# Will this change to a Trainium2 kernel pass its check?

The kernel runs 3 model parts in a row (w2v, aftf, olmo1) on the 8 cores of one Trainium2 chip. It is written with Tile and Bass and kept as a source tree under src/, which a build step joins into one file. The check builds it, runs it in the instruction-level simulator with the race detector on, and compares the outputs with a reference. The source before the change passes.

## The change

~~~diff
--- a/src/aftf/own.py
+++ b/src/aftf/own.py
@@ -16,21 +16,21 @@
         self.z, self.h = space.tile(wide, F32, "aftf_z"), space.tile(wide, BF16, "aftf_h2")
         env.nc.gpsimd.tensor_tensor(self.res[:], x, env.cols["aftf_b_o"].unsqueeze(2).broadcast_to(wide), ALU.add)
         cols = env.cols
-        self.norm = FeatureNorm(env, space, 4, self.z[:], self.zb, EPS, "aftf_fn2", cols["aftf_g_m"])
+        self.norm = FeatureNorm(env, space, 4, self.zb[:], self.zb, EPS, "aftf_fn2", cols["aftf_g_m"])
     def project(self):
-        nc = self.env.nc
-        acc = Accumulators(self.env, (3,), OWN, "aftf_o_ps")
-        first = project(self.env, acc, lambda k: self.w_o[k // 4].view[:, k % 4, :], lambda k: self.own[:, k, :])
-        acc.drain(lambda ps, m: nc.vector.tensor_tensor(self.z[:, m, :], ps, self.res[:, m, :], ALU.add))
-        nc.scalar.copy(self.zb[:], self.z[:])
+        self.acc = Accumulators(self.env, (3,), OWN, "aftf_o_ps")
+        first = project(self.env, self.acc, lambda k: self.w_o[k // 4].view[:, k % 4, :], lambda k: self.own[:, k, :])
+        self._add(self.zb)
         for block in self.w_o:
             block.done()
         return first
+    def _add(self, out):
+        self.acc.drain(lambda ps, m: self.env.nc.vector.tensor_tensor(out[:, m, :], ps, self.res[:, m, :], ALU.add))
     def second_norm(self):
         cols, wide = self.env.cols, [P, KT, OWN]
         load = tables.switch(self.env, tables.LOGEXP)
         self.norm.mean()
-        self.norm.variance(load, then=tables.GELU)
+        self.norm.variance(load, then=tables.GELU, beside=lambda: self._add(self.z))
         self.norm.finish(self.h)
         self.env.nc.gpsimd.tensor_tensor(self.z[:], self.z[:], cols["aftf_b_mdown"].unsqueeze(2).broadcast_to(wide), ALU.add)
 
--- a/src/common/mlp.py
+++ b/src/common/mlp.py
@@ -35,13 +35,13 @@
         (j, i), counter = divmod(t, TILES), self.act_count
         up = self.weights[j][0]
         self.touched += [up, self.h, ps]
-        self.gelus += [ps, hid, self.b_up[0]]
+        self.gelus += [ps, hid, self.b_up]
         wait(nc.tensor, counter, self.gelu_at.get(t - len(self.ups)))
         for k in range(KT):
             w = up[:].rearrange("p (k n) -> p k n", k=KT)[:, k, i * P : (i + 1) * P]
             last = nc.tensor.matmul(ps[:], w, self.act(k), start=k == 0, stop=k == KT - 1)
         wait(nc.scalar, self.pe, self.pe.up(last))
-        self.gelu_at[t] = counter.up(nc.scalar.activation(hid[:], ps[:], ACT.Gelu_apprx_tanh, bias=self.b_up[1][:, t : t + 1]))
+        self.gelu_at[t] = counter.up(nc.scalar.activation(hid[:], ps[:], ACT.Gelu_apprx_tanh, bias=self.b_up[:, t : t + 1]))
     def _down(self, done, t):
         nc, hid, (j, i) = self.env.nc, self.hids[t % len(self.hids)], divmod(t, TILES)
         down = self.weights[j][1]
--- a/src/common/norm.py
+++ b/src/common/norm.py
@@ -60,9 +60,11 @@
         if load is not None:
             keep_behind(self.env, first, load)
         return tables.switch(self.env, then, behind=last) if then else None
-    def variance(self, load=None, then=None):
+    def variance(self, load=None, then=None, beside=None):
         self.spread()
         self.gained()
+        if beside is not None:
+            beside()
         return self.root(load, then)
     def finish(self, out):
         nc, row = self.env.nc, self.rstd[:].unsqueeze(1).broadcast_to([P, KT // len(self.parts), self.n])
--- a/src/olmo1/finish.py
+++ b/src/olmo1/finish.py
@@ -4,8 +4,9 @@
     env.links.scatter([(land, rows[:])], "R t (S c) -> S (R t) c", behind)
     res = space.tile([P, ROW_TILES, OUT], BF16, "olmo_res")
     return res, env.nc.sync.dma_start(res[:], land[0:TOKENS, :].rearrange("(t p) c -> p t c", p=P))
-def send_share(env, land, part, t, behind):
-    env.links.scatter([(land.share[t][:], part[:])], "R p (S c) -> S p R c", behind)
+def send_share(env, land, part, t, behind, half=None):
+    cols = slice(0, OUT) if half is None else slice(half * OUT // 2, (half + 1) * OUT // 2)
+    env.links.scatter([(land.share[t][:, :, cols], part[:])], "R p (S c) -> S p R c", behind)
 def add_shares(env, land, res, t):
     nc = env.nc
     ps = env.arena.bank(4 + t, [P, OUT], F32, "share_ps")
--- a/src/olmo1/glu.py
+++ b/src/olmo1/glu.py
@@ -1,4 +1,4 @@
-from src.common.base import ACT, ALU, BANK, BF16, F32, KT, P
+from src.common.base import ACT, ALU, BANK, BF16, CORES, F32, KT, P
 from src.common.section import free, section, wait
 from src.olmo1.config import BLOCK, HID_TILES, SENDERS, TOKENS, WIDTH
 TILES = BLOCK // P
@@ -56,29 +56,34 @@
 class Down:
     def __init__(self, env, blocks, hid):
         self.env, self.blocks, self.hid = env, blocks, hid
+    @staticmethod
+    def _chunk(x, c):
+        return x.rearrange("p (s c t) -> p s c t", s=CORES, t=BANK // CORES)[:, :, c, :]
     def _products(self, t, c, ps):
-        rows, cols = slice(t * P, (t + 1) * P), slice(c * BANK, (c + 1) * BANK)
+        rows = slice(t * P, (t + 1) * P)
         def product(i):
-            w = self.blocks[i // 2].view[:, i % 2, cols]
+            w = self._chunk(self.blocks[i // 2].view[:, i % 2, :], c)
             return self.env.nc.tensor.matmul(ps[:], self.hid[:, i, rows], w, start=i == 0, stop=i == HID_TILES - 1)
         return [product(i) for i in range(HID_TILES)]
+    def _keep(self, copy, part, c, ps):
+        return copy(self._chunk(part[:], c), ps[:].rearrange("p (s t) -> p s t", s=CORES))
     def _banks(self, t):
         return [self.env.arena.bank(4 * (1 - t) + c, [P, BANK], F32, "down_ps") for c in range(WIDTH // BANK)]
     def first(self, part):
         nc, starts = self.env.nc, []
         for c, ps in enumerate(self._banks(0)):
             starts.append(self._products(0, c, ps)[-1])
-            copy = nc.vector.tensor_copy if c % 2 else nc.scalar.copy
-            copy(part[:, c * BANK : (c + 1) * BANK], ps[:])
+            self._keep(nc.vector.tensor_copy if c % 2 else nc.scalar.copy, part, c, ps)
         return starts[0]
-    def second(self, part):
-        env, nc, banks = self.env, self.env.nc, self._banks(1)
+    def second(self, part, half):
+        env, nc, chunks = self.env, self.env.nc, range(2 * half, 2 * half + 2)
+        banks = [self._banks(1)[c] for c in chunks]
         pe, act, dve = (env.counters[n] for n in ("pe", "act", "dve"))
         with section(env, "down", pe, act, dve) as done:
-            for c, ps in enumerate(banks):
+            for c, ps in zip(chunks, banks):
                 engine, copy, counter = (nc.vector, nc.vector.tensor_copy, dve) if c % 2 else (nc.scalar, nc.scalar.copy, act)
                 wait(engine, pe, pe.up(self._products(1, c, ps)[-1]))
-                counter.up(copy(part[:, c * BANK : (c + 1) * BANK], ps[:]))
+                counter.up(self._keep(copy, part, c % 2, ps))
             free(done, pe, [self.hid, *banks, *(b.slot for b in self.blocks)])
             free(done, act, [part, *banks[0::2]])
             free(done, dve, [part, *banks[1::2]])
--- a/src/olmo1/plan.py
+++ b/src/olmo1/plan.py
@@ -27,14 +27,16 @@
     def first_half(self):
         self.products.rest(range(2, HID_TILES // 2))
         self.hid = self.products.rest(range(HID_TILES // 2, HID_TILES))
-        self.parts = [self.space.tile([P, WIDTH], BF16, f"part{t}") for t in range(ROW_TILES)]
+        self.parts = [self.space.tile([P, WIDTH], BF16, "part0")]
         self.down = glu.Down(self.env, self.weights.down, self.hid)
         return self.down.first(self.parts[0])
     def second_half(self, lands):
         env = self.env
         finish.send_share(env, lands, self.parts[0], 0, self.arrived)
-        self.down.second(self.parts[1])
-        finish.send_share(env, lands, self.parts[1], 1, self.arrived)
+        halves = [self.space.tile([P, WIDTH // 2], BF16, f"part1_{i}") for i in range(2)]
+        for i, part in enumerate(halves):
+            self.down.second(part, i)
+            finish.send_share(env, lands, part, 1, self.arrived, i)
         for t in range(ROW_TILES):
             if t:
                 warm(env, 6, 2.5)
--- a/src/schedule.py
+++ b/src/schedule.py
@@ -34,18 +34,18 @@
             w2v.project(lands)
             w2v.mlp(lands, aftf.prepare)
             aftf.enter(w2v.next_tokens(), w2v.space.over(), lands.h1, w2v)
-            w2v.fill(6)
+            w2v.fill(9)
             fold = olmo1.start_fold()
             fold.step(1)
             odd_sent = w2v.send_next(y0, aftf.keys())
             aftf.mix(lands.mix1, w2v.fill)
             env.links.arrive(odd_sent, [y0])
-            w2v.fill(5)
+            w2v.fill(7)
             fold.step(2)
             aftf.project(lands.mix1)
-        with session(env, SecondLands(env, y0), 13) as lands:
+        with session(env, SecondLands(env, y0), 14) as lands:
             aftf.second_norm(lands.h2)
-            w2v.fill(10)
+            w2v.fill(9)
             y1, summed = aftf.mlp(lands.share, fold, lambda: w2v.finish(lands.rest_share))
             olmo1.weights.load_last(env, summed)
             olmo1.enter(y1, lands.unit)
--- a/src/w2v/own.py
+++ b/src/w2v/own.py
@@ -1,10 +1,11 @@
 import concourse.bass as bass
 from src.common.base import ALU, BF16, D, F32, KT, P
-from src.common.norm import FeatureNorm
+from src.common.mlp import TILES
+from src.common.norm import FeatureNorm, bias_through
 from src.common.order import wait_for
 from src.common.project import Accumulators, project
 from src.common.rows import from_rows
-from src.w2v.config import EPS, EVEN, HEAD_ROWS, ODD, OWN, TAIL
+from src.w2v.config import EPS, EVEN, HEAD_ROWS, HID, ODD, OWN, TAIL
 def load_rows(env, space):
     queue, x, n = env.nc.sync, env.ins["w2v_x"], EVEN + ODD
     pid = queue.partition_id()
@@ -28,16 +29,26 @@
         self.env, self.w_o, self.mix, self.z, self.res = env, w_o, mix, z[:, :, cols], res[:, :, cols]
         self.cols, self.acc = cols, Accumulators(env, banks, n, f"{name}_o_ps")
         self.zb = space.tile([P, KT, n], BF16, f"{name}_zb")
-        gain, bias = env.cols["w2v_g_m"], env.cols["w2v_b_m"]
-        self.norm = FeatureNorm(env, space, stat, self.z, self.zb, EPS, name, gain, bias, kept)
+        self.norm = FeatureNorm(env, space, stat, self.zb[:], self.zb, EPS, name, env.cols["w2v_g_m"], kept=kept)
     def project(self, ms=range(KT)):
         return project(self.env, self.acc, lambda k: self.w_o[k // 4].view[:, k % 4, :], lambda k: self.mix[:, k, self.cols], ms)
-    def add(self):
-        nc = self.env.nc
-        self.acc.drain(lambda ps, m: nc.vector.tensor_tensor(self.z[:, m, :], ps, self.res[:, m, :], ALU.add))
-        nc.scalar.copy(self.zb[:], self.z)
+    def add(self, out):
+        self.acc.drain(lambda ps, m: self.env.nc.vector.tensor_tensor(out[:, m, :], ps, self.res[:, m, :], ALU.add))
+    def mean(self):
+        self.add(self.zb)
+        self.norm.mean()
+    def keep(self):
+        self.norm.gained()
+        self.add(self.z)
     def finish(self, h):
         return self.norm.finish(h)
+def up_bias(env, weights):
+    shift, out = env.hold.tile([P, KT], BF16, "w2v_shift_m"), env.hold.tile([P, HID // P], F32, "w2v_up_bias")
+    env.nc.vector.tensor_copy(shift[:], env.cols["w2v_b_m"])
+    views = [up[:].rearrange("p (k n) -> p k n", k=KT) for up, _ in weights]
+    tile = lambda i, k: views[i // TILES][:, k, i % TILES * P : (i % TILES + 1) * P]
+    bias_through(env, 4, tile, shift, env.cols["w2v_b_up"], out[:], "w2v_up_bias")
+    return out
 def add_bias(env, z, behind):
     bias = env.cols["w2v_b_down"]
     wait_for(env, env.nc.gpsimd.tensor_tensor(z[:], z[:], bias.unsqueeze(2).broadcast_to([P, KT, OWN]), ALU.add), behind)
--- a/src/w2v/plan.py
+++ b/src/w2v/plan.py
@@ -33,31 +33,31 @@
         res = own.residual(env, scratch, *self.rows)
         ahead = own.Part(env, w_o, lands.mix, res, self.z, NEXT, (0,), 3, scratch, None, "w2v_next")
         behind = own.Part(env, w_o, lands.mix, res, self.z, REST, (1, 2), 1, scratch, self.side.over(), "w2v_rest")
-        warm(env, 5, 3.0)
+        self.b_up = own.up_bias(env, self.weights.mlp)
+        warm(env, 5, 1.0)
         ahead.project()
-        ahead.add()
         behind.project(range(0, KT // 2))
-        ahead.norm.mean()
+        ahead.mean()
         behind.project(range(KT // 2, KT))
         for block in w_o:
             block.done()
-        ahead.norm.variance()
+        ahead.norm.spread()
+        ahead.keep()
+        ahead.norm.root()
         ahead.finish(self.h_next[:])
         env.links.quad_gather(lands.next[:], self.h_next[:].rearrange("p k t -> p (k t)"))
-        behind.add()
-        warm(env, 4, 2.0)
-        behind.norm.mean()
+        warm(env, 4, 1.5)
+        behind.mean()
         env.stream.more(3, behind.norm.spread())
-        behind.norm.gained()
+        behind.keep()
         behind.norm.root(then=tables.GELU)
         normed = behind.finish(self.h_rest[:])
         env.links.quad_gather(lands.rest[:], self.h_rest[:].rearrange("p k t -> p (k t)"))
         own.add_bias(env, self.z, normed)
         self.thirds, self.land = list(range(THIRDS)), lands.rest
     def _pass(self, land, cols, acc, banks, space, name):
-        act, b_up = land[:].rearrange("p q (k t) -> p q k t", k=KT), (self.env.cols.tiles["w2v"], self.env.cols["w2v_b_up"])
-        n = QUAD * (cols.stop - cols.start)
-        return Pass(self.env, self.weights.mlp, land, lambda k: act[:, :, k, cols], n, b_up, acc, banks, space, name)
+        act, n = land[:].rearrange("p q (k t) -> p q k t", k=KT), QUAD * (cols.stop - cols.start)
+        return Pass(self.env, self.weights.mlp, land, lambda k: act[:, :, k, cols], n, self.b_up, acc, banks, space, name)
     def mlp(self, lands, beside):
         env, nc = self.env, self.env.nc
         acc = Accumulators(env, (4, 5, 6, 7), QUAD * ODD, "w2v_acc")
~~~

## Review

Nothing has been read yet beyond the diff, which moves the bank drains, splits part1 in olmo1 into halves, and folds a bias in w2v. This read of src/common/norm.py asks what variance, gained and spread read and write.

~~~text
$ cat -n src/common/norm.py | sed -n '1,80p'
1	from src.common import tables
2	from src.common.base import ACT, ALU, BF16, D, F32, KT, P
3	from src.common.order import keep_behind
4	def inverse_std(env, out, var, eps):
5	    first = env.nc.scalar.activation(out, var, ACT.Ln, bias=env.consts.eps[eps][: var.shape[0], :])
6	    return first, env.nc.scalar.activation(out, out, ACT.Exp, scale=-0.5)
7	class RowStats:
8	    def __init__(self, env, space, most, turns):
9	        stats, aggr = env.nc.vector.BN_STATS_DIM, env.nc.vector.BN_AGGR_DIM
10	        self.env, self.most, self.taken, self.last = env, most, [], None
11	        self.stats = space.turns(turns, [P, 2, stats], F32, "row_stats")
12	        self.mv = space.turns(turns, [P, most, aggr], F32, "row_mv")
13	        self.minus = space.turns(turns, [P, most], F32, "row_minus")
14	        self.rstd = space.turns(turns, [P, most], F32, "row_rstd")
15	    def take(self, x, name):
16	        nc, stats = self.env.nc, self.stats()
17	        if not self.taken:
18	            self.open = self.mv()
19	        for h in range(2):
20	            nc.vector.bn_stats(stats[:, h, :], x[:, h * (D // 2) : (h + 1) * (D // 2)])
21	        self.last = nc.vector.bn_aggr(self.open[:, len(self.taken), :], stats[:].rearrange("p h s -> p (h s)"))
22	        self.taken.append(name)
23	    def close(self, eps):
24	        n, mv, minus, rstd = len(self.taken), self.open, self.minus(), self.rstd()
25	        self.env.nc.vector.tensor_scalar(minus[:, :n], mv[:, :n, 0], -1.0, None, ALU.mult)
26	        inverse_std(self.env, rstd[:, :n], mv[:, :n, 1], eps)
27	        names, self.taken = self.taken, []
28	        return {t: (minus[:, i : i + 1], rstd[:, i : i + 1]) for i, t in enumerate(names)}
29	class FeatureNorm:
30	    def __init__(self, env, space, bank, z, zb, eps, name, gain=None, bias=None, kept=None):
31	        self.env, self.z, self.zb, self.eps, self.n, self.gain, self.bias = env, z, zb, eps, z.shape[2], gain, bias
32	        kept, wide = kept or space, [P, KT, self.n]
33	        parts = 2 if self.n > P else 1
34	        self.parts = [slice(i * KT // parts, (i + 1) * KT // parts) for i in range(parts)]
35	        self.c = kept.tile(wide, F32, f"{name}_centred")
36	        self.sq = space.tile(wide, BF16, f"{name}_square")
37	        self.rstd = kept.tile([P, self.n], F32, f"{name}_rstd")
38	        self.stat = lambda what: env.arena.bank(bank, [P, self.n], F32, f"{name}_{what}")
39	    def _average(self, x, what):
40	        out = self.stat(what)
41	        for k in range(KT):
42	            self.last = self.env.nc.tensor.matmul(out[:], self.env.consts.mean[:], x[:, k, :], start=k == 0, stop=k == KT - 1)
43	        return out
44	    def _columns(self, column, half):
45	        return column[:, half].unsqueeze(2).broadcast_to([P, KT // len(self.parts), self.n])
46	    def mean(self):
47	        nc, mean = self.env.nc, self._average(self.zb, "mean")
48	        row = mean[:].unsqueeze(1).broadcast_to([P, KT // len(self.parts), self.n])
49	        for half in self.parts:
50	            nc.vector.tensor_tensor(self.c[:, half, :], self.z[:, half, :], row, ALU.subtract)
51	            nc.scalar.activation(self.sq[:, half, :], self.c[:, half, :], ACT.Square)
52	    def gained(self):
53	        for half in self.parts if self.gain is not None else ():
54	            self.env.nc.vector.tensor_tensor(self.c[:, half, :], self.c[:, half, :], self._columns(self.gain, half), ALU.mult)
55	    def spread(self):
56	        self.var = self._average(self.sq, "var")
57	        return self.last
58	    def root(self, load=None, then=None):
59	        first, last = inverse_std(self.env, self.rstd[:], self.var[:], self.eps)
60	        if load is not None:
61	            keep_behind(self.env, first, load)
62	        return tables.switch(self.env, then, behind=last) if then else None
63	    def variance(self, load=None, then=None):
64	        self.spread()
65	        self.gained()
66	        return self.root(load, then)
67	    def finish(self, out):
68	        nc, row = self.env.nc, self.rstd[:].unsqueeze(1).broadcast_to([P, KT // len(self.parts), self.n])
69	        for half in self.parts:
70	            product = out if self.bias is None else self.c
71	            last = nc.vector.tensor_tensor(product[:, half, :], self.c[:, half, :], row, ALU.mult)
72	        for half in self.parts if self.bias is not None else ():
73	            last = nc.vector.tensor_tensor(out[:, half, :], self.c[:, half, :], self._columns(self.bias, half), ALU.add)
74	        return last
75	def bias_through(env, bank, weights, shift, own, out, name):
76	    tiles = out.shape[1]
77	    ps = env.arena.bank(bank, [P, tiles], F32, f"{name}_ps")
78	    for i in range(tiles):
79	        for k in range(KT):
80	            env.nc.tensor.matmul(ps[:, i : i + 1], weights(i, k), shift[:, k : k + 1], start=k == 0, stop=k == KT - 1)
~~~

The change also edits src/w2v/plan.py. This read asks where z, side, hold and weights lie in the order of the phases.

~~~text
$ cat -n src/w2v/plan.py | sed -n '1,80p'
1	from src.common import tables
2	from src.common.base import BF16, F32, KT, P, QUAD
3	from src.common.mlp import Pass
4	from src.common.project import Accumulators
5	from src.common.warm import warm
6	from src.aftf.config import W2V_BYTES
7	from src.w2v import output, own
8	from src.w2v.attend import attend
9	from src.w2v.config import EVEN, NEXT, NEXT_BYTES_AT, ODD, OWN, REST, REST_AT, REST_END, TAIL, THIRD, THIRDS, VECTORS
10	from src.w2v.loads import Weights, loads
11	class W2v:
12	    def __init__(self, env):
13	        self.env, self.weights = env, Weights(env, env.stream.plan(loads(env.ins)))
14	        self.y = env.hold.tile([P, KT, OWN], BF16, "y0")
15	    def attend(self, land, side, more_loads):
16	        env = self.env
17	        def small_loads():
18	            env.cols.load(env, env.hold, 6, "w2v", VECTORS, env.nc.sync)
19	            more_loads()
20	            self.side = side.sub(4096)
21	            self.rows = own.load_rows(env, self.side.over())
22	        attend(env, small_loads, self.weights, land)
23	        env.cols.turn(env, "w2v")
24	    def project(self, lands):
25	        env, w_o, self.space = self.env, self.weights.w_o, self.env.arena.space("work")
26	        self.z = self.space.tile([P, KT, OWN], F32, "w2v_z")
27	        self.h_next = self.space.tile([P, KT, ODD], BF16, "w2v_h_next")
28	        self.h_rest = self.space.tile([P, KT, TAIL + EVEN], BF16, "w2v_h_rest")
29	        self.hids = self.space.sub(1024)
30	        self.rest_parts = self.space.tile([P, QUAD, THIRDS, KT, THIRD], BF16, "w2v_rest_parts")
31	        self.scratch = scratch = self.space.over()
32	        assert scratch.at - env.arena.base["work"] == W2V_BYTES
33	        res = own.residual(env, scratch, *self.rows)
34	        ahead = own.Part(env, w_o, lands.mix, res, self.z, NEXT, (0,), 3, scratch, None, "w2v_next")
35	        behind = own.Part(env, w_o, lands.mix, res, self.z, REST, (1, 2), 1, scratch, self.side.over(), "w2v_rest")
36	        warm(env, 5, 3.0)
37	        ahead.project()
38	        ahead.add()
39	        behind.project(range(0, KT // 2))
40	        ahead.norm.mean()
41	        behind.project(range(KT // 2, KT))
42	        for block in w_o:
43	            block.done()
44	        ahead.norm.variance()
45	        ahead.finish(self.h_next[:])
46	        env.links.quad_gather(lands.next[:], self.h_next[:].rearrange("p k t -> p (k t)"))
47	        behind.add()
48	        warm(env, 4, 2.0)
49	        behind.norm.mean()
50	        env.stream.more(3, behind.norm.spread())
51	        behind.norm.gained()
52	        behind.norm.root(then=tables.GELU)
53	        normed = behind.finish(self.h_rest[:])
54	        env.links.quad_gather(lands.rest[:], self.h_rest[:].rearrange("p k t -> p (k t)"))
55	        own.add_bias(env, self.z, normed)
56	        self.thirds, self.land = list(range(THIRDS)), lands.rest
57	    def _pass(self, land, cols, acc, banks, space, name):
58	        act, b_up = land[:].rearrange("p q (k t) -> p q k t", k=KT), (self.env.cols.tiles["w2v"], self.env.cols["w2v_b_up"])
59	        n = QUAD * (cols.stop - cols.start)
60	        return Pass(self.env, self.weights.mlp, land, lambda k: act[:, :, k, cols], n, b_up, acc, banks, space, name)
61	    def mlp(self, lands, beside):
62	        env, nc = self.env, self.env.nc
63	        acc = Accumulators(env, (4, 5, 6, 7), QUAD * ODD, "w2v_acc")
64	        self._pass(lands.next, slice(0, ODD), acc, (0, 3), self.scratch, "w2v_next_mlp").run()
65	        parts = self.scratch.tile([P, QUAD, KT, ODD], BF16, "w2v_next_parts")
66	        def keep(ps, m):
67	            copy = nc.vector.tensor_copy if m.start // acc.per % 2 else nc.scalar.copy
68	            copy(parts[:, :, m, :].rearrange("p q m t -> p m q t"), ps.rearrange("p m (q t) -> p m q t", q=QUAD))
69	        acc.drain(keep)
70	        env.links.quad_scatter(lands.next_share[:], parts[:].rearrange("p q m t -> p q (m t)"))
71	        beside()
72	        total = output.total(env, lands.next_share, 0, slice(0, KT * ODD))
73	        output.add_up(env, total[:].rearrange("p (m t) -> p m t", m=KT), self.z, self.y, NEXT)
74	        self._next_third()
75	    def _next_third(self):
76	        env, i = self.env, self.thirds[0]
77	        self.acc = Accumulators(env, (6, 7), QUAD * THIRD, f"w2v_acc{i}")
78	        space = env.arena.space("work", skip=self.hids.at - env.arena.base["work"], size=1024)
79	        self.rest = self._pass(self.land, slice(i * THIRD, (i + 1) * THIRD), self.acc, (0, 5), space, f"w2v_rest_mlp{i}")
80	    def fill(self, count):
~~~

norm.py line 38 takes the statistics bank from env.arena. This read of src/common/arena.py, the likely home of tile placement and PSUM banks, asks how space.tile, over and bank place memory.

~~~text
$ cat -n src/common/arena.py | sed -n '1,58p'
1	from math import prod
2	from concourse import mybir
3	from src.common.base import KIB
4	SLOT_BYTES = 8 * KIB
5	SLOTS = 11
6	ZONES = dict(hold=12 * KIB, lands=38 * KIB, work=36 * KIB, mlp=4 * SLOT_BYTES, ring=SLOTS * SLOT_BYTES)
7	LONG = 6 * KIB
8	SIDE = LONG + 19968
9	LIMIT = 207 * KIB + 768
10	ALIGN = 32
11	BANK_BYTES = 2 * KIB
12	class Arena:
13	    def __init__(self, stack, tc):
14	        assert sum(ZONES.values()) <= LIMIT, sum(ZONES.values())
15	        self.sbuf = stack.enter_context(tc.sbuf_pool(name="arena", bufs=1))
16	        self.psum = stack.enter_context(tc.psum_pool(name="banks", bufs=1))
17	        self.base, at = {}, 0
18	        for name, size in ZONES.items():
19	            self.base[name] = at
20	            at += size
21	    @staticmethod
22	    def base_of_slot(n):
23	        return n * SLOT_BYTES
24	    def space(self, zone, skip=0, size=None):
25	        end = self.base[zone] + (ZONES[zone] if size is None else skip + size)
26	        assert end <= self.base[zone] + ZONES[zone]
27	        return Space(self, zone, self.base[zone] + skip, end)
28	    def bank(self, number, shape, dtype, name):
29	        assert number * BANK_BYTES + prod(shape[1:]) * mybir.dt.size(dtype) <= 8 * BANK_BYTES
30	        return self.psum.tile(shape, dtype, name=name, offset=number * BANK_BYTES)
31	    def banks(self, numbers, shape, dtype, name):
32	        return Turns(lambda i: self.bank(numbers[i % len(numbers)], shape, dtype, name))
33	class Turns:
34	    def __init__(self, make):
35	        self.make, self.count = make, 0
36	    def __call__(self):
37	        self.count += 1
38	        return self.make(self.count - 1)
39	class Space:
40	    def __init__(self, arena, zone, at, end):
41	        self.arena, self.zone, self.at, self.end = arena, zone, at, end
42	    def _take(self, shape, dtype):
43	        at, size = self.at, prod(shape[1:]) * mybir.dt.size(dtype)
44	        self.at += -(-size // ALIGN) * ALIGN
45	        assert self.at <= self.end, f"{self.zone}: {self.at - self.end} bytes too many"
46	        return at
47	    def tile(self, shape, dtype, name):
48	        return self.arena.sbuf.tile(shape, dtype, name=name, offset=self._take(shape, dtype))
49	    def turns(self, n, shape, dtype, name):
50	        places = [self._take(shape, dtype) for _ in range(n)]
51	        return Turns(lambda i: self.arena.sbuf.tile(shape, dtype, name=name, offset=places[i % n]))
52	    def sub(self, size):
53	        at = self.at
54	        self.at += -(-size // ALIGN) * ALIGN
55	        assert self.at <= self.end
56	        return Space(self.arena, self.zone, at, self.at)
57	    def over(self):
58	        return Space(self.arena, self.zone, self.at, self.end)
~~~

plan.py line 35 gives the behind Part banks (1, 2) then 1, and norm.py line 38 takes the statistics bank anew at each call; the hazards are that behind.keep may read an accumulator in bank 1 after the mean took it, and the bytes of the new tiles. Does own.py map the third number to the statistics bank?

~~~text
$ cat -n src/w2v/own.py | sed -n '1,43p'
1	import concourse.bass as bass
2	from src.common.base import ALU, BF16, D, F32, KT, P
3	from src.common.norm import FeatureNorm
4	from src.common.order import wait_for
5	from src.common.project import Accumulators, project
6	from src.common.rows import from_rows
7	from src.w2v.config import EPS, EVEN, HEAD_ROWS, ODD, OWN, TAIL
8	def load_rows(env, space):
9	    queue, x, n = env.nc.sync, env.ins["w2v_x"], EVEN + ODD
10	    pid = queue.partition_id()
11	    rows = space.tile([n, D], BF16, "own_rows")
12	    queue.dma_start(rows[:], x[bass.ds(pid * n, n), :])
13	    tail = space.tile([TAIL, D], BF16, "own_tail_rows")
14	    queue.dma_start(tail[:], x[bass.ds(pid * TAIL + HEAD_ROWS, TAIL), :])
15	    return rows, tail
16	def residual(env, space, rows, tail):
17	    nc, b, n = env.nc, env.cols["w2v_b_o"], EVEN + ODD
18	    out = space.tile([P, KT, OWN], F32, "w2v_res")
19	    ps = from_rows(env, 6, tail, TAIL, "own_tail")
20	    nc.vector.tensor_tensor(out[:, :, 0:TAIL], ps[:], b.unsqueeze(2).broadcast_to([P, KT, TAIL]), ALU.add)
21	    ps = from_rows(env, 7, rows, n, "own")
22	    for parity, at in ((0, TAIL), (1, TAIL + EVEN)):
23	        nc.vector.tensor_tensor(out[:, :, at : at + EVEN], ps[:, :, parity::2], b.unsqueeze(2).broadcast_to([P, KT, EVEN]), ALU.add)
24	    return out
25	class Part:
26	    def __init__(self, env, w_o, mix, res, z, cols, banks, stat, space, kept, name):
27	        n = cols.stop - cols.start
28	        self.env, self.w_o, self.mix, self.z, self.res = env, w_o, mix, z[:, :, cols], res[:, :, cols]
29	        self.cols, self.acc = cols, Accumulators(env, banks, n, f"{name}_o_ps")
30	        self.zb = space.tile([P, KT, n], BF16, f"{name}_zb")
31	        gain, bias = env.cols["w2v_g_m"], env.cols["w2v_b_m"]
32	        self.norm = FeatureNorm(env, space, stat, self.z, self.zb, EPS, name, gain, bias, kept)
33	    def project(self, ms=range(KT)):
34	        return project(self.env, self.acc, lambda k: self.w_o[k // 4].view[:, k % 4, :], lambda k: self.mix[:, k, self.cols], ms)
35	    def add(self):
36	        nc = self.env.nc
37	        self.acc.drain(lambda ps, m: nc.vector.tensor_tensor(self.z[:, m, :], ps, self.res[:, m, :], ALU.add))
38	        nc.scalar.copy(self.zb[:], self.z)
39	    def finish(self, h):
40	        return self.norm.finish(h)
41	def add_bias(env, z, behind):
42	    bias = env.cols["w2v_b_down"]
43	    wait_for(env, env.nc.gpsimd.tensor_tensor(z[:], z[:], bias.unsqueeze(2).broadcast_to([P, KT, OWN]), ALU.add), behind)
~~~

The hazards remain open: norm.py line 38 reallocates its bank per statistic, and the diff drains the accumulators twice. Does project.py show how many banks the accumulators hold, when they are allocated, and whether drain releases anything that a second drain would miss?

~~~text
$ cat -n src/common/project.py | sed -n '1,22p'
1	from src.common.base import BANK, F32, KT, P
2	class Accumulators:
3	    def __init__(self, env, numbers, n, name):
4	        self.n, self.per = n, BANK // n
5	        assert len(numbers) * self.per >= KT
6	        self.held = [env.arena.bank(b, [P, self.per, n], F32, f"{name}{i}") for i, b in enumerate(numbers)]
7	    def __getitem__(self, m):
8	        return self.held[m // self.per][:, m % self.per, :]
9	    def opens_bank(self, m):
10	        return m % self.per == 0
11	    def drain(self, fn):
12	        for i, bank in enumerate(self.held):
13	            m = slice(i * self.per, min((i + 1) * self.per, KT))
14	            if m.start < KT:
15	                fn(bank[:, : m.stop - m.start, :], m)
16	def project(env, acc, weights, act, ms=range(KT)):
17	    first = None
18	    for m in ms:
19	        for k in range(KT):
20	            mm = env.nc.tensor.matmul(acc[m], weights(k)[:, m * P : (m + 1) * P], act(k), start=k == 0, stop=k == KT - 1)
21	            first = first or mm
22	    return first
~~~

Own.py line 26 maps the third number to stat, and project.py line 6 holds the accumulators from construction, so mean in bank 1 overlaps the behind accumulator that keep drains again. What are the values of NEXT, REST, OWN, ODD in src/w2v/config.py, which give the width of each accumulator?

~~~text
$ cat -n src/w2v/config.py | sed -n '1,23p'
1	from src.common.base import P
2	TOKENS = 1280
3	TILES = TOKENS // P
4	SEG = 640
5	SEGS = TOKENS // SEG
6	SEG_TILES = SEG // P
7	E = 64
8	HEADS = 2
9	SCALE = 0.125
10	EPS = 1e-5
11	CHUNKS = (((0, 2), (2, 5)), ((0, 3), (3, 5)))
12	HALF = SEG // 2
13	TAIL, EVEN, ODD = 32, 64, 64
14	OWN = TAIL + EVEN + ODD
15	REST = slice(0, TAIL + EVEN)
16	NEXT = slice(TAIL + EVEN, OWN)
17	HEAD_ROWS = 1024
18	REST_AT, REST_END = 5120, 5120 + 2 * 2048
19	NEXT_BYTES_AT = 34 * 1024
20	HID = 1024
21	THIRD = 32
22	THIRDS = (TAIL + EVEN) // THIRD
23	VECTORS = ["w2v_b_o", "w2v_g_m", "w2v_b_m", "w2v_b_up", "w2v_b_down"]
~~~

arena.py line 30 gives each bank as a tile at a fixed offset of one pool. Which docs lines state what happens when a placed tile meets bytes that are still used later?

~~~text
$ grep -rnE '(placed tile|tile\(.*offset|offset=N|placed at|Deadlock detected|slot_waits|manual_schedule)' docs
(library or docs, not printed)
~~~

The docs grep pointed to 02-tile.md lines 48 to 62 on placed tiles that overlap. Do these lines say that a first write waits for the earlier tile's latest reader, or that a later read sees foreign bytes?

~~~text
$ cat -n docs/trainium-docs/programming-models/02-tile.md | sed -n '44,72p'
(library or docs, not printed)
~~~

The docs lines say that the first write of a placed tile waits for the last use of tiles written before it on the same bytes. The docs grep also pointed to 02-tile.md lines 184 to 206 on manual schedules, with line 206 on a written order that cannot run. Does the text around these lines confirm that waits for data or bytes are still added inside the region?

~~~text
$ cat -n docs/trainium-docs/programming-models/02-tile.md | sed -n '180,212p'
(library or docs, not printed)
~~~

Nothing read so far shows whether this kernel keeps program order on the engines. Do the lines of src/schedule.py set the scheduling mode, with a manual region that covers w2v.project and aftf.project?

~~~text
$ cat -n src/schedule.py | sed -n '1,59p'
1	from contextlib import ExitStack
2	from src.aftf.plan import Aftf
3	from src.common.arena import SIDE, SLOTS, Arena
4	from src.common.base import BF16, D, ENG, P
5	from src.common.columns import Columns
6	from src.common.consts import Consts
7	from src.common.env import Env
8	from src.common.exchange import session
9	from src.common.lands import FirstLands, SecondLands
10	from src.common.section import Counter
11	from src.common.stream import SLOT, Stream
12	from src.olmo1 import config as olmo1_config
13	from src.olmo1.plan import Olmo1
14	from src.w2v.plan import W2v
15	def begin(stack, tc, ins, outs):
16	    env = Env(tc, tc.nc, ins, outs)
17	    env.arena = Arena(stack, tc)
18	    env.hold = env.arena.space("hold")
19	    stack.enter_context(tc.manual_schedule(engines={ENG.PE, ENG.SP, ENG.Activation, ENG.DVE}))
20	    env.consts, env.cols = Consts(env), Columns()
21	    env.counters = {engine: Counter(env, engine) for engine in ("pe", "act", "dve")}
22	    env.stream = Stream(env, env.arena.space("ring").turns(SLOTS, [P, SLOT], BF16, "slot"))
23	    return env
24	def run(tc, ins, outs):
25	    with ExitStack() as stack:
26	        env = begin(stack, tc, ins, outs)
27	        w2v, aftf, olmo1 = W2v(env), Aftf(env), Olmo1(env)
28	        y0 = env.nc.dram_tensor("land_y0", [1280, D], BF16)[:, :]
29	        with session(env, FirstLands(env, y0), 7) as lands:
30	            side = env.arena.space("lands", skip=SIDE)
31	            w2v.attend(lands.mix, side, lambda: aftf.small_loads(side, olmo1_config.VECTORS))
32	            env.cols.turn(env, "rest")
33	            aftf.near.exponentials()
34	            w2v.project(lands)
35	            w2v.mlp(lands, aftf.prepare)
36	            aftf.enter(w2v.next_tokens(), w2v.space.over(), lands.h1, w2v)
37	            w2v.fill(6)
38	            fold = olmo1.start_fold()
39	            fold.step(1)
40	            odd_sent = w2v.send_next(y0, aftf.keys())
41	            aftf.mix(lands.mix1, w2v.fill)
42	            env.links.arrive(odd_sent, [y0])
43	            w2v.fill(5)
44	            fold.step(2)
45	            aftf.project(lands.mix1)
46	        with session(env, SecondLands(env, y0), 13) as lands:
47	            aftf.second_norm(lands.h2)
48	            w2v.fill(10)
49	            y1, summed = aftf.mlp(lands.share, fold, lambda: w2v.finish(lands.rest_share))
50	            olmo1.weights.load_last(env, summed)
51	            olmo1.enter(y1, lands.unit)
52	            w2v.add_rest(lands.rest_share)
53	            first = olmo1.hidden(lands.unit)
54	            rest_sent = w2v.send_rest(y0, first)
55	            y1_sent = olmo1.send_rows(lands, first)
56	            env.links.store(outs[0][:, :], y0, rest_sent)
57	            env.links.store(outs[1][:, :], lands.y1, y1_sent)
58	            olmo1.first_half()
59	            olmo1.second_half(lands)
~~~

Schedule.py line 19 puts PE, SP, Activation and DVE in written order. Do the lines of aftf/own.py show the banks of the accumulators and statistics there, as a comparison for the double drain?

~~~text
$ cat -n src/aftf/own.py | sed -n '1,35p'
1	from src.common import tables
2	from src.common.base import ALU, BF16, F32, KT, P
3	from src.common.norm import FeatureNorm
4	from src.common.project import Accumulators, project
5	from src.aftf.config import EPS, OWN
6	def first_norm(env, space, x):
7	    return FeatureNorm(env, space, 3, x, x, EPS, "aftf_fn", env.cols["aftf_g_a"])
8	def gather_norm(env, norm, h, land):
9	    norm.finish(h)
10	    env.links.gather([(land[:].rearrange("p r k t -> p r (k t)"), h[:].rearrange("p k t -> p (k t)"))], "R p f -> S p R f")
11	class Own:
12	    def __init__(self, env, space, x, w_o, mix):
13	        self.env, self.space, self.w_o, self.own = env, space, w_o, mix
14	        wide = [P, KT, OWN]
15	        self.res, self.zb = space.tile(wide, F32, "aftf_res"), space.tile(wide, BF16, "aftf_zb")
16	        self.z, self.h = space.tile(wide, F32, "aftf_z"), space.tile(wide, BF16, "aftf_h2")
17	        env.nc.gpsimd.tensor_tensor(self.res[:], x, env.cols["aftf_b_o"].unsqueeze(2).broadcast_to(wide), ALU.add)
18	        cols = env.cols
19	        self.norm = FeatureNorm(env, space, 4, self.z[:], self.zb, EPS, "aftf_fn2", cols["aftf_g_m"])
20	    def project(self):
21	        nc = self.env.nc
22	        acc = Accumulators(self.env, (3,), OWN, "aftf_o_ps")
23	        first = project(self.env, acc, lambda k: self.w_o[k // 4].view[:, k % 4, :], lambda k: self.own[:, k, :])
24	        acc.drain(lambda ps, m: nc.vector.tensor_tensor(self.z[:, m, :], ps, self.res[:, m, :], ALU.add))
25	        nc.scalar.copy(self.zb[:], self.z[:])
26	        for block in self.w_o:
27	            block.done()
28	        return first
29	    def second_norm(self):
30	        cols, wide = self.env.cols, [P, KT, OWN]
31	        load = tables.switch(self.env, tables.LOGEXP)
32	        self.norm.mean()
33	        self.norm.variance(load, then=tables.GELU)
34	        self.norm.finish(self.h)
35	        self.env.nc.gpsimd.tensor_tensor(self.z[:], self.z[:], cols["aftf_b_mdown"].unsqueeze(2).broadcast_to(wide), ALU.add)
~~~

aftf/own.py keeps the accumulators of Own.project in bank 3 and the statistics of aftf_fn2 in bank 4, apart. The session counts 13 and 14 in schedule.py remain unexplained, and a count mismatch could refuse the kernel while it is traced. Do these lines of exchange.py show what the count compares with, and the scatter call that send_share uses?

~~~text
$ cat -n src/common/exchange.py | sed -n '1,74p'
1	from contextlib import contextmanager
2	import concourse.bass as bass
3	from src.common.base import ALL, CORES, ENG, QUAD
4	from src.common.order import wait_for
5	from src.common.routes import ARMS, ENGINES, engines_into_first, quad, route_to_first
6	class Links:
7	    def __init__(self, env, cc):
8	        self.env, self.cc, self.free = env, cc, list(cc.sems)
9	    def gather(self, pairs, pattern, behind=None):
10	        self._send(pairs, dict(repeat=pattern), behind)
11	    def gather_halves(self, lands, h, senders=CORES):
12	        flat, n = [land[:].rearrange("p r k t -> p r (k t)") for land in lands], h.shape[1] * h.shape[2] // len(lands)
13	        own = h[:].rearrange("p k t -> p (k t)")
14	        pairs = [(land, own[:, i * n : (i + 1) * n]) for i, land in enumerate(flat)]
15	        if senders == CORES:
16	            for pair in pairs:
17	                self.gather([pair], "R p f -> S p R f")
18	            return
19	        sems = [self.free.pop(0) for _ in pairs]
20	        for arm in self.env.tc.SwitchCoreId([ENG.Pool], n=ARMS):
21	            for sem, (dst, src) in zip(sems, pairs):
22	                if arm.logical % CORES < senders:
23	                    inc = self.cc.remote_dma_broadcast_einops(dst, src, remote_sem=sem, repeat="R p f -> S p R f")
24	        for sem, (dst, _) in zip(sems, pairs):
25	            self.cc.wait_inc(sem, inc * senders // CORES, acquire=[dst])
26	    def scatter(self, pairs, pattern, behind=None):
27	        self._send(pairs, dict(rearrange=pattern), behind)
28	    def _send(self, pairs, how, behind=None):
29	        sem, total = self.free.pop(0), 0
30	        for dst, src in pairs:
31	            total += self.cc.remote_dma_broadcast_einops(dst, src, remote_sem=sem, **how)
32	            wait_for(self.env, self.cc.last_trigger, behind)
33	        self.cc.wait_inc(sem, total, acquire=[dst for dst, _ in pairs])
34	    def quad_gather(self, land, src):
35	        self._quad(land, lambda me, i: (land[:, me, :], src))
36	    def quad_scatter(self, land, src):
37	        self._quad(land, lambda me, i: (land[:, me, :], src[:, i, :]))
38	    def _quad(self, land, part):
39	        sem = self.free.pop(0)
40	        for arm in self.env.tc.SwitchCoreId([ENG.Pool], n=ARMS):
41	            me, cores = quad(arm)
42	            pieces = []
43	            for i, core in enumerate(cores):
44	                (dst, src), where = part(me, i), dict(rid=core.rid, pnc=core.pnc, write_sem=sem.sem) if core is not None else {}
45	                pieces.append(([bass.Src(src)], [bass.Dst(dst, **where)]))
46	            self.cc.remote_dma_fused([bass.RemoteDMATransfer(dma_engine_mask=ENGINES, pieces=pieces)])
47	        self.cc.wait_inc(sem, ENGINES.bit_length() * (QUAD - 1), acquire=[land])
48	    def to_first(self, pairs, behind=None):
49	        env, sem = self.env, self.free.pop(0)
50	        for arm in env.tc.SwitchCoreId([ENG.Pool], n=ARMS):
51	            rank, first, mask = route_to_first(arm)
52	            for dst, src in pairs:
53	                if rank == 0 and dst(0) is not None:
54	                    wait_for(env, env.nc.gpsimd.dma_start(dst(0), src), behind)
55	                elif rank:
56	                    route = dict(pid=first.pnc, routing_id=first.rid, dma_engine_mask=mask)
57	                    wait_for(env, self.cc.remote_dma(dst(rank), src, remote_sem=sem, **route), behind)
58	        return sem, len(pairs)
59	    def arrive(self, sent, lands):
60	        sem, count = sent
61	        for arm in self.env.tc.SwitchCoreId([ENG.Pool], n=ARMS):
62	            if arm.logical % CORES == 0:
63	                self.cc.wait_inc(sem, count * engines_into_first(arm), acquire=lands)
64	    def store(self, out, land, sent):
65	        env = self.env
66	        for arm in env.tc.SwitchCoreId([ENG.Pool], n=ARMS):
67	            if arm.logical % CORES == 0:
68	                self.cc.wait_inc(sent[0], sent[1] * engines_into_first(arm), acquire=[land])
69	                env.nc.gpsimd.dma_start(out, land)
70	@contextmanager
71	def session(env, lands, sems):
72	    with env.tc.collective(replica_groups=ALL, shared_outs=lands.all(), sems=sems) as cc:
73	        env.links = Links(env, cc)
74	        yield lands
~~~

The exchange lines show that each call of _send pops one semaphore, of which SecondLands gets 14. The encoding of the sliced destination of send_share is left open. The question for the check is whether bank 1 stops the build first.

## Verdict

1. The change drains the accumulators of w2v's two Parts twice: mean() writes zb, and keep() writes z from PSUM after the mean. Before, one add() read PSUM before norm.mean.
2. w2v/plan.py line 35, unchanged, gives behind banks (1, 2) and statistics bank 1. Project.py lines 4 to 6: per is 512 // 96 = 5, so held[0] fills 5*96*4 = 1920 bytes of bank 1. Norm.py line 38 places the mean tile, 96*4 = 384 bytes, at the start of the same bank.
3. Tile makes the first write of a placed tile wait for the last use of tiles written before it on the same bytes (02-tile.md line 48). That last use is now the DVE drain in keep().
4. Schedule.py line 19 keeps PE and DVE in written order. The DVE subtraction of norm.py line 50 stands before that drain and needs the mean. The mean matmul (line 42) waits for the drain: a cycle, which the build refuses with a deadlock.
5. Closed: ahead uses bank 0 with statistics in 3, and aftf/own.py bank 3 with 4. Each call of _send pops one semaphore (exchange.py line 29), so 14 serves the extra send.
6. Open, weighed as smaller: the bytes of the new tiles; the sliced scatter destination; the bias tile in gelus; the larger fills.

Forecast: deadlock.

## The check

~~~text
tile_stack_w2v_aftf_olmo1.py: 44 modules, 1684 lines
E   concourse.bass_interp.DeadlockException: Deadlock detected!
E   Tile w2v_rest_mean_1669 (needed by I-1670, InstMatmult from src/common/norm.py:42) is waiting for a slot of tag 'offset=2048 bytes=2048 bufs=1 align_bytes=32' of pool 'banks' (bufs=1); all of that tag's slots are held by w2v_rest_o_ps0_1168.
E   If the tiles on a line above must be live at the same time, raise bufs= for their tag or give some of them another tag.
E   If tiles on the same bytes must be live at the same time, give one of them other bytes, for example with offset= or a larger ring window.
Core 0 deadlocked waiting for tile slot w2v_rest_mean_1669 (space=PSUM, bytes=262144, tag=Some("offset=2048 bytes=2048 bufs=1 align_bytes=32_banks_98")) in I-1670
(cores stuck: [0]; every core's waits and its program are in check.log)
1 failed
~~~

## Finding the cause

The check stopped the build: w2v_rest_mean in bank 1 waits for w2v_rest_o_ps0, as traced. The cure is another statistics bank for behind, so later users of each bank matter. Do the changed plan.py lines show which banks come next, with every step between the two drains?

~~~text
$ cat -n src/w2v/plan.py | sed -n '24,103p'
24	    def project(self, lands):
25	        env, w_o, self.space = self.env, self.weights.w_o, self.env.arena.space("work")
26	        self.z = self.space.tile([P, KT, OWN], F32, "w2v_z")
27	        self.h_next = self.space.tile([P, KT, ODD], BF16, "w2v_h_next")
28	        self.h_rest = self.space.tile([P, KT, TAIL + EVEN], BF16, "w2v_h_rest")
29	        self.hids = self.space.sub(1024)
30	        self.rest_parts = self.space.tile([P, QUAD, THIRDS, KT, THIRD], BF16, "w2v_rest_parts")
31	        self.scratch = scratch = self.space.over()
32	        assert scratch.at - env.arena.base["work"] == W2V_BYTES
33	        res = own.residual(env, scratch, *self.rows)
34	        ahead = own.Part(env, w_o, lands.mix, res, self.z, NEXT, (0,), 3, scratch, None, "w2v_next")
35	        behind = own.Part(env, w_o, lands.mix, res, self.z, REST, (1, 2), 1, scratch, self.side.over(), "w2v_rest")
36	        self.b_up = own.up_bias(env, self.weights.mlp)
37	        warm(env, 5, 1.0)
38	        ahead.project()
39	        behind.project(range(0, KT // 2))
40	        ahead.mean()
41	        behind.project(range(KT // 2, KT))
42	        for block in w_o:
43	            block.done()
44	        ahead.norm.spread()
45	        ahead.keep()
46	        ahead.norm.root()
47	        ahead.finish(self.h_next[:])
48	        env.links.quad_gather(lands.next[:], self.h_next[:].rearrange("p k t -> p (k t)"))
49	        warm(env, 4, 1.5)
50	        behind.mean()
51	        env.stream.more(3, behind.norm.spread())
52	        behind.keep()
53	        behind.norm.root(then=tables.GELU)
54	        normed = behind.finish(self.h_rest[:])
55	        env.links.quad_gather(lands.rest[:], self.h_rest[:].rearrange("p k t -> p (k t)"))
56	        own.add_bias(env, self.z, normed)
57	        self.thirds, self.land = list(range(THIRDS)), lands.rest
58	    def _pass(self, land, cols, acc, banks, space, name):
59	        act, n = land[:].rearrange("p q (k t) -> p q k t", k=KT), QUAD * (cols.stop - cols.start)
60	        return Pass(self.env, self.weights.mlp, land, lambda k: act[:, :, k, cols], n, self.b_up, acc, banks, space, name)
61	    def mlp(self, lands, beside):
62	        env, nc = self.env, self.env.nc
63	        acc = Accumulators(env, (4, 5, 6, 7), QUAD * ODD, "w2v_acc")
64	        self._pass(lands.next, slice(0, ODD), acc, (0, 3), self.scratch, "w2v_next_mlp").run()
65	        parts = self.scratch.tile([P, QUAD, KT, ODD], BF16, "w2v_next_parts")
66	        def keep(ps, m):
67	            copy = nc.vector.tensor_copy if m.start // acc.per % 2 else nc.scalar.copy
68	            copy(parts[:, :, m, :].rearrange("p q m t -> p m q t"), ps.rearrange("p m (q t) -> p m q t", q=QUAD))
69	        acc.drain(keep)
70	        env.links.quad_scatter(lands.next_share[:], parts[:].rearrange("p q m t -> p q (m t)"))
71	        beside()
72	        total = output.total(env, lands.next_share, 0, slice(0, KT * ODD))
73	        output.add_up(env, total[:].rearrange("p (m t) -> p m t", m=KT), self.z, self.y, NEXT)
74	        self._next_third()
75	    def _next_third(self):
76	        env, i = self.env, self.thirds[0]
77	        self.acc = Accumulators(env, (6, 7), QUAD * THIRD, f"w2v_acc{i}")
78	        space = env.arena.space("work", skip=self.hids.at - env.arena.base["work"], size=1024)
79	        self.rest = self._pass(self.land, slice(i * THIRD, (i + 1) * THIRD), self.acc, (0, 5), space, f"w2v_rest_mlp{i}")
80	    def fill(self, count):
81	        while count > 0 and self.thirds:
82	            count -= self.rest.step(count)
83	            if not self.rest.left():
84	                self._keep_third(self.thirds.pop(0))
85	                if self.thirds:
86	                    self._next_third()
87	    def _keep_third(self, i):
88	        nc, parts = self.env.nc, self.rest_parts
89	        def keep(ps, m):
90	            nc.scalar.copy(parts[:, :, i, m, :].rearrange("p q m t -> p m q t"), ps.rearrange("p m (q t) -> p m q t", q=QUAD))
91	        self.acc.drain(keep)
92	    def finish(self, land):
93	        self.fill(1000)
94	        self.env.links.quad_scatter(land[:], self.rest_parts[:].rearrange("p q i m t -> p q (i m t)"))
95	    def add_rest(self, land):
96	        env, n = self.env, KT * THIRD
97	        for i in range(THIRDS):
98	            total = output.total(env, land, 5 + i, slice(i * n, (i + 1) * n))
99	            cols = slice(REST.start + i * THIRD, REST.start + (i + 1) * THIRD)
100	            output.add_up(env, total[:].rearrange("p (m t) -> p m t", m=KT), self.z, self.y, cols)
101	        self.rest_rows = output.turn_rest(env, env.arena.space("work", skip=REST_AT, size=REST_END - REST_AT), self.y)
102	    def next_tokens(self):
103	        return self.y[:, :, NEXT]
~~~

Bank 5 is one candidate, since plan.py warms it, and warm.py line 5 places a tile there. Does warm.py show that PE writes the warm tile and whether anything reads it afterwards?

~~~text
$ cat -n src/common/warm.py | sed -n '1,7p'
1	from src.common.base import BANK, F32, P
2	def warm(env, bank, us):
3	    mean = env.consts.mean[:]
4	    moving = mean.unsqueeze(1).broadcast_to([P, BANK // P, P])
5	    ps = env.arena.bank(bank, [P, BANK], F32, "warm_ps")
6	    for _ in range(round(us / 0.265)):
7	        env.nc.tensor.matmul(ps[:].rearrange("p (t c) -> p t c", c=P), mean, moving, start=True, stop=True)
~~~

Aftf now holds bank 3 from its projection until the second drain in second_norm, and aftf/mlp.py line 11 places banks by tile index. Do these lines show when those banks and bank 4 are first written?

~~~text
$ cat -n src/aftf/mlp.py | sed -n '1,60p'
1	from src.common.base import ACT, ALU, BF16, CORES, F32, KT, P
2	from src.common.norm import bias_through
3	from src.common.section import free, section, wait
4	from src.aftf.config import HID_TILES, OWN, TOKENS, W2V_BYTES
5	class SharedMlp:
6	    def __init__(self, env, space, weights, h, b_up):
7	        self.env, self.weights, self.h, self.b_up = env, weights, h, b_up
8	        self.hid = space.tile([P, HID_TILES, TOKENS], BF16, "aftf_hid")
9	        work = env.arena.space("work", skip=W2V_BYTES)
10	        self.parts = [work.tile([P, CORES, KT // 2, OWN], BF16, f"aftf_part{i}") for i in range(2)]
11	        self.ups = [env.arena.bank(i, [P, TOKENS], F32, f"aftf_up_ps{i}") for i in range(HID_TILES)]
12	    def biases(self):
13	        env, up = self.env, self.weights.up.view
14	        shift = env.hold.tile([P, KT], BF16, "aftf_shift_m")
15	        env.nc.vector.tensor_copy(shift[:], env.cols["aftf_b_m"])
16	        self.bias = env.hold.tile([P, HID_TILES], F32, "aftf_up_bias")
17	        bias_through(env, 4, lambda i, k: up[:, k, i * P : (i + 1) * P], shift, self.b_up, self.bias[:], "aftf_up_bias")
18	    def up(self):
19	        nc, up, first = self.env.nc, self.weights.up.view, None
20	        for half in range(2):
21	            for i, ps in enumerate(self.ups):
22	                for k in range(half * KT // 2, (half + 1) * KT // 2):
23	                    act = self.h[half][:, :, k % (KT // 2), :]
24	                    mm = nc.tensor.matmul(ps[:], up[:, k, i * P : (i + 1) * P], act, start=k == 0, stop=k == KT - 1, skip_group_check=True)
25	                    first = first or mm
26	                if half:
27	                    nc.scalar.activation(self.hid[:, i, :], ps[:], ACT.Gelu_apprx_tanh, bias=self.bias[:, i : i + 1])
28	        self.weights.up.done()
29	        return first
30	    def down(self):
31	        env, nc, weights = self.env, self.env.nc, self.weights.down
32	        pe, act = env.counters["pe"], env.counters["act"]
33	        banks = [env.arena.bank(b, [P, TOKENS], F32, f"aftf_down_ps{b}") for b in range(HID_TILES)]
34	        emptied = {}
35	        with section(env, "aftf_down", pe, act) as done:
36	            for m in range(KT):
37	                ps, (half, at) = banks[m % len(banks)], divmod(m, KT // 2)
38	                wait(nc.tensor, act, emptied.get(m - len(banks)))
39	                for i in range(HID_TILES):
40	                    w = weights.view[:, i, m * P : (m + 1) * P]
41	                    last = nc.tensor.matmul(ps[:], w, self.hid[:, i, :], start=i == 0, stop=i == HID_TILES - 1)
42	                wait(nc.scalar, pe, pe.up(last))
43	                copy = nc.scalar.copy(self.parts[half][:, :, at, :], ps[:].rearrange("p (s t) -> p s t", t=OWN))
44	                emptied[m] = act.up(copy)
45	                if at == KT // 2 - 1:
46	                    free(done, act, [self.parts[half]])
47	            free(done, pe, [self.hid, weights.slot, *banks])
48	            free(done, act, banks)
49	        weights.done()
50	    def send(self, lands):
51	        flat = "p s m t -> p s (m t)"
52	        self.env.links.scatter([(land[:], part[:].rearrange(flat)) for land, part in zip(lands, self.parts)], "R p S a -> S p R a")
53	    def add_up(self, lands, z, y):
54	        nc, ps, first = self.env.nc, self.env.arena.bank(4, [P, 2, KT // 2 * OWN], F32, "aftf_sum_ps"), None
55	        for half, land in enumerate(lands):
56	            for r in range(CORES):
57	                mm = nc.tensor.matmul(ps[:, half], self.env.consts.identity[:], land[:, r, :], start=r == 0, stop=r == CORES - 1)
58	                first = first or mm
59	        nc.vector.tensor_tensor(y[:].rearrange("p m t -> p (m t)"), ps[:].rearrange("p h c -> p (h c)"), z[:].rearrange("p m t -> p (m t)"), ALU.add)
60	        return first
~~~

Schedule.py calls second_norm and mlp through the plan of aftf, of which no line has been read. Do these lines show where the mlp object is made, before or after the second drain of bank 3?

~~~text
$ cat -n src/aftf/plan.py | sed -n '1,63p'
1	from src.common import tables
2	from src.common.base import BF16, KT, P
3	from src.aftf import own
4	from src.aftf.config import OWN, TOKENS, VECTORS
5	from src.aftf.features import Features, biases
6	from src.aftf.loads import Weights, loads
7	from src.aftf.mlp import SharedMlp
8	from src.aftf.near import Near
9	class Aftf:
10	    def __init__(self, env):
11	        self.env, self.weights = env, Weights(env.stream.plan(loads(env.ins)))
12	    def small_loads(self, side, more_vectors):
13	        env = self.env
14	        env.cols.load(env, env.hold, 7, "rest", VECTORS + more_vectors, env.nc.sync)
15	        self.near = Near(env, side)
16	    def prepare(self):
17	        self.near.turn()
18	        self.bias = biases(self.env, self.weights)
19	        self.near.keep()
20	    def enter(self, x, space, land, w2v):
21	        env, self.x, self.space = self.env, x, space
22	        load = tables.switch(env, tables.LOGEXP)
23	        norm = own.first_norm(env, space, x)
24	        h = space.tile([P, KT, OWN], BF16, "aftf_h")
25	        self.mixed = space.tile([P, TOKENS], BF16, "aftf_mix")
26	        norm.mean()
27	        w2v.turn_next()
28	        norm.variance(load, then=tables.GELU)
29	        own.gather_norm(env, norm, h, land)
30	        self.features = Features(env, space.over(), self.weights, self.bias, land, self.near.turned)
31	    def keys(self):
32	        self.features.keys()
33	        self.env.stream.more(3, self.features.first)
34	        return self.features.first
35	    def mix(self, land, fill):
36	        f = self.features
37	        f.values()
38	        f.turn_keys()
39	        fill(1)
40	        f.denominator()
41	        f.gates()
42	        f.turn_values()
43	        fill(1)
44	        f.mix(self.mixed[:])
45	        self.env.links.scatter([(land[:], self.mixed[:])], "R p (S a) -> S p R a")
46	    def project(self, land):
47	        self.own = own.Own(self.env, self.space.over(), self.x, self.weights.w_o, land)
48	        self.env.stream.more(2, self.own.project())
49	    def second_norm(self, land):
50	        self.own.second_norm()
51	        self.env.links.gather_halves(land, self.own.h)
52	        self.shared = SharedMlp(self.env, self.own.space.over(), self.weights, land, self.env.cols["aftf_b_mup"])
53	    def mlp(self, land, fold, rest):
54	        env, m = self.env, self.shared
55	        m.biases()
56	        fold.step(3)
57	        env.stream.more(3, m.up())
58	        fold.step(2)
59	        m.down()
60	        m.send(land)
61	        rest()
62	        y = env.hold.tile([P, KT, OWN], BF16, "y1")
63	        return y, m.add_up(land, self.own.z, y)
~~~

Warm.py only writes its tile with PE, and aftf/plan.py makes SharedMlp, whose up and down banks start at 0 while its biases and its sum take bank 4, at line 52 after the second drain, so aftf's bank 3 is clear. Bank 5 has its warm matmuls written before and w2v_acc after. Does the check pass with behind's statistics there?

The message names w2v_rest_mean, needed by the matmul of norm.py line 42, waiting for bank 1 (offset 2048), held by w2v_rest_o_ps0. Plan.py line 35 gives behind accumulators in banks 1 and 2 and statistics in bank 1. The change makes behind.mean (line 50) drain the accumulators into zb and behind.keep (line 52) drain them again into z, so bank 1 stays in use past the mean. DVE, held in written order by schedule.py line 19, subtracts the mean before that second drain; PE cannot write the mean until the drain is over. The split of add into the two drains in own.py set it off, as the bank number in plan.py was left at 1.

~~~diff
--- a/src/w2v/plan.py
+++ b/src/w2v/plan.py
@@ -32,7 +32,7 @@
         assert scratch.at - env.arena.base["work"] == W2V_BYTES
         res = own.residual(env, scratch, *self.rows)
         ahead = own.Part(env, w_o, lands.mix, res, self.z, NEXT, (0,), 3, scratch, None, "w2v_next")
-        behind = own.Part(env, w_o, lands.mix, res, self.z, REST, (1, 2), 1, scratch, self.side.over(), "w2v_rest")
+        behind = own.Part(env, w_o, lands.mix, res, self.z, REST, (1, 2), 5, scratch, self.side.over(), "w2v_rest")
         self.b_up = own.up_bias(env, self.weights.mlp)
         warm(env, 5, 1.0)
         ahead.project()
~~~

The build likely gets past w2v_rest_mean, because bank 5 is held by the warm tile alone when the behind statistics come, and the check likely passes. The sliced destination of the share scatter and the lengthened fills remain risks.

~~~text
tile_stack_w2v_aftf_olmo1.py: 44 modules, 1684 lines
Relative error of output 0 in the simulator: 3.576e-03
Relative error of output 1 in the simulator: 4.559e-03
Relative error of output 2 in the simulator: 5.598e-03
1 passed
~~~

## Why

The build failed on PSUM bank 1. In src/w2v/plan.py, behind has accumulators in banks 1 and 2, and the change left its statistics in bank 1. The change drains the accumulators into zb before the mean and again into z in keep(), after it. The matmul writing w2v_rest_mean therefore waited for w2v_rest_o_ps0, whose second drain stands behind the mean subtraction on DVE, which schedule.py keeps in written order. The check printed "Deadlock detected!" naming these two tiles. Changing only the statistics bank from 1 to 5 gave "1 passed"; moving the drain instead was not run.

In these runs, statistics in an accumulator's bank held while its one drain preceded the mean, and failed once a second drain followed it; with two drains, statistics in a bank apart held.

Read before the verdict: src/common/norm.py:1-80, src/w2v/plan.py:1-80, src/common/arena.py:1-58, src/w2v/own.py:1-43, src/common/project.py:1-22, src/w2v/config.py:1-23, docs/trainium-docs/programming-models/02-tile.md:44-72, docs/trainium-docs/programming-models/02-tile.md:180-212, src/schedule.py:1-59, src/aftf/own.py:1-35, src/common/exchange.py:1-74.
